# Will this change to a Trainium2 kernel pass its check?

The kernel runs 4 model parts in a row (falcon, t5enc, olmo, t5dec) on the 8 cores of one Trainium2 chip. It is written with Tile and Bass and kept as a source tree under src/, which a build step joins into one file. The check builds it, runs it in the instruction-level simulator with the race detector on, and compares the outputs with a reference. The source before the change passes.

## The change

~~~diff
--- a/src/common/plan.py
+++ b/src/common/plan.py
@@ -29,13 +29,13 @@
     "kc": _all(CROSS, 4 * KB),
     "vc": _all(CROSS + 4 * KB, 4 * KB),
     "ht": _at((HT, 24, "start e_attn"), (HT, 8, "e_out o_qkv")),
-    "ht2": _at((HT + 24 * KB, 8, "start e_in"), (HT + 8 * KB, 16, "e_out o_qkv")),
+    "ht2": _at((HT + 24 * KB, 8, "start e_in"), (HT + 8 * KB, 16, "e_out o_out")),
     "xt": _at((HT + 24 * KB, 8, "o_in o_mlp"), (HT + 24 * KB, 8, "d_in d_mlp")),
-    "mixf": _at((HT, 8, "o_attn o_out"), (HT, 4, "d_self d_cross")),
-    "yf": _at((HT + 8 * KB, 8, "o_out o_mlp"), (HT + 4 * KB, 4, "d_self d_mlp")),
-    "x1t": _at((HT + 16 * KB, 8, "o_out d_in")),
+    "mixf": _at((HT, 8, "o_attn o_attn"), (HT, 4, "d_self d_cross")),
+    "yf": _at((WORK, 8, "o_out o_out"), (HT + 16 * KB, 8, "o_mlp o_mlp"), (HT + 4 * KB, 4, "d_self d_mlp")),
+    "x1t": _at((HT, 8, "o_out d_in")),
     "hidf": _at((Y, 24, "o_mlp o_mlp"), (Y, 12, "d_mlp d_mlp")),
-    "hidf2": _at((HT, 8, "o_mlp o_mlp")),
+    "hidf2": _at((HT + 8 * KB, 8, "o_mlp o_mlp")),
     "squared": _at((QKV + 9 * KB, 4, "o_out o_out"), (ROWS, 4, "o_mlp d_mlp")),
     "squares": _at((QKV + 13 * KB, 2, "o_out o_out"), (ROWS + 4 * KB, 2, "o_mlp d_mlp")),
     "scale": _at((QKV + 15 * KB, 1, "o_out o_out"), (ROWS + 6 * KB, 1, "o_mlp d_mlp")),
@@ -69,7 +69,7 @@
     "ysend": _at((Y + 16 * KB, 8, "start o_out")),
     "yrecv": _at((Y, 16, "f_attn o_out")),
     "stream": _all(STREAM, TOP - STREAM),
-    "early": _at((WORK, 24, "f_mlp e_qkv"), (WORK, 24, "e_mlp o_qkv"), (WORK, 24, "o_out o_mlp")),
+    "early": _at((WORK, 24, "f_mlp e_qkv"), (WORK, 24, "e_mlp o_qkv"), (WORK + 8 * KB, 16, "o_out o_mlp")),
     "late": _at((WORK + 24 * KB, 8, "f_mlp e_in"), (HT + 12 * KB, 4, "d_cross d_mlp")),
 }
 def check():
--- a/src/common/stream.py
+++ b/src/common/stream.py
@@ -67,8 +67,14 @@
         self.live = [u for u in self.live if u.key not in keys]
         self._pump()
     def _pump(self):
-        while self.waiting and not any(self.waiting[0].meets(u) for u in self.live):
-            self._start(self.waiting.pop(0))
+        stuck, waiting, self.waiting = False, self.waiting, []
+        for unit in waiting:
+            if unit.spot == "stream":
+                stuck = stuck or any(unit.meets(u) for u in self.live)
+            if stuck and unit.spot == "stream":
+                self.waiting.append(unit)
+            else:
+                self._start(unit)
     def _start(self, unit):
         shape, source = list(unit.source.shape), unit.source
         tile = unit.k.put(unit.spot, shape, BF, unit.lo)
--- a/src/olmo/config.py
+++ b/src/olmo/config.py
@@ -16,7 +16,7 @@
     yield "w_o", by_row(w("w_o")), "tiles", "stream"
     yield from [(*run, "tiles", "stream") for run in up_runs(ins)[:4]]
 def late_loads(ins):
-    yield from [(*run, "tiles", spot) for run, spot in zip(up_runs(ins)[4:], ["early"] * 3 + ["extra"])]
+    yield from [(*run, "tiles", spot) for run, spot in zip(up_runs(ins)[4:], ["early", "early", "stream", "extra"])]
     yield from down_loads(ins["olmo_w_down"], TILES)
 def up_runs(ins):
     gate, up = (runs(name, by_row(ins["olmo_" + name]), RUN) for name in ("w_gate", "w_up"))
--- a/src/olmo/layer.py
+++ b/src/olmo/layer.py
@@ -27,15 +27,15 @@
     yield fork(Side(publish.steps(k, x, OLMO, k.outs[1], "y1_main"), True))
     yield idle(columns.FLIGHT)
     k = k.at("o_out", HIGH)
+    late(k)
     outs = [k.arena.bank(bank, [P, c.TOKENS], F32) for bank in HIGH[:2]]
     for m, out in enumerate(outs):
         yield busy(columns.project(k, k.stream.use("olmo.w_o"), mixed, out[:], m))
     k.stream.done("olmo.w_o")
-    yield join(before[0])
     x1t = k.put("x1t", [P, KT, c.TOKENS], BF)
     yield from add_normed(k, xt, outs, vecs["g_a2"], x1t)
+    yield join(before[0])
     k = k.at("o_mlp", HIGH)
-    late(k)
     weights = Runs(k.stream, "olmo.w_gate", c.RUN), Runs(k.stream, "olmo.w_up", c.RUN), lambda i, r, j: k.stream.use(f"olmo.w_down{i}").tiles[0][:, r, j, :]
     mlp = WideGlu(k, ACT.Silu, c.TILES, x1t, *weights, [("hidf", 0), ("hidf", 8192), ("hidf", 16384), ("hidf2", 0)])
     yield from mlp.up(join(before[1]), lambda m: m % 2 and k.stream.done(f"olmo.w_gate{m // 2}", f"olmo.w_up{m // 2}"))
~~~

## Review

The diff moves yf, x1t, hidf2 and early and changes the stage spans of ht2 and mixf in src/common/plan.py, with intervals named by stages. Which byte offsets do WORK, HT, QKV, Y and the other tiles have, and how does the plan check overlaps?

~~~text
$ cat -n src/common/plan.py | sed -n '1,80p'
1	KB = 1024
2	STAGES = (
3	    "start f_in f_qkv f_attn f_out f_mlp e_in e_qkv e_attn e_out e_mlp "
4	    "o_in o_qkv o_attn o_out o_mlp d_in d_self d_cross d_mlp"
5	).split()
6	CONST, ROWS, CROSS, HT, QKV, WORK, Y, STREAM, TOP = (n * KB for n in (0, 6, 26, 34, 66, 82, 123, 147, 207))
7	def _all(offset, size):
8	    return [(offset, size, "start", "d_mlp")]
9	def _at(*places):
10	    return [(offset, int(size * KB), *when.split()) for offset, size, when in places]
11	def _attn(offset, size):
12	    return _at(*((offset, size, when) for when in ("f_attn f_out", "e_attn e_out", "o_attn o_attn", "d_self d_cross")))
13	def _heads(offset, small):
14	    return _at((offset, 4, "f_qkv f_out"), (offset, 4, "e_qkv e_out"), (small, 1, "o_qkv o_attn"), (small, 1, "d_self d_cross"))
15	SPOTS = {
16	    "ident": _all(CONST, 256),
17	    "sel": _all(CONST + 256, 2048),
18	    "pick": _all(CONST + 2304, 128),
19	    "ones": _all(CONST + 2432, 256),
20	    "causal": _all(CONST + 2688, 512),
21	    "eps": _all(CONST + 3200, 32),
22	    "vecs": _all(CONST + 3232, 992),
23	    "onesf": _all(CONST + 4224, 512),
24	    "stat": _all(CONST + 4736, 1408),
25	    "x": _at((ROWS, 8, "start o_out")),
26	    "xn": _at((ROWS + 8 * KB, 4, "start o_out")),
27	    "hown": _at((ROWS + 12 * KB, 4, "start o_out")),
28	    "yrow": _at((ROWS + 16 * KB, 4, "start o_out")),
29	    "kc": _all(CROSS, 4 * KB),
30	    "vc": _all(CROSS + 4 * KB, 4 * KB),
31	    "ht": _at((HT, 24, "start e_attn"), (HT, 8, "e_out o_qkv")),
32	    "ht2": _at((HT + 24 * KB, 8, "start e_in"), (HT + 8 * KB, 16, "e_out o_qkv")),
33	    "xt": _at((HT + 24 * KB, 8, "o_in o_mlp"), (HT + 24 * KB, 8, "d_in d_mlp")),
34	    "mixf": _at((HT, 8, "o_attn o_out"), (HT, 4, "d_self d_cross")),
35	    "yf": _at((HT + 8 * KB, 8, "o_out o_mlp"), (HT + 4 * KB, 4, "d_self d_mlp")),
36	    "x1t": _at((HT + 16 * KB, 8, "o_out d_in")),
37	    "hidf": _at((Y, 24, "o_mlp o_mlp"), (Y, 12, "d_mlp d_mlp")),
38	    "hidf2": _at((HT, 8, "o_mlp o_mlp")),
39	    "squared": _at((QKV + 9 * KB, 4, "o_out o_out"), (ROWS, 4, "o_mlp d_mlp")),
40	    "squares": _at((QKV + 13 * KB, 2, "o_out o_out"), (ROWS + 4 * KB, 2, "o_mlp d_mlp")),
41	    "scale": _at((QKV + 15 * KB, 1, "o_out o_out"), (ROWS + 6 * KB, 1, "o_mlp d_mlp")),
42	    "own": _at((QKV, 1, "o_out o_out"), (ROWS + 8 * KB, 1, "o_mlp d_mlp")),
43	    "own2": _at((ROWS + 9 * KB, 2, "d_in d_mlp")),
44	    "extra": _at((WORK + 28 * KB, 8, "o_out o_mlp")),
45	    "temp": _at((WORK + 24 * KB, 4, "o_out o_out"), (ROWS + 12 * KB, 4, "o_mlp d_in")),
46	    "orow": _at((ROWS + 16 * KB, 4, "d_in d_mlp")),
47	    "h": _at((WORK + 24 * KB, 4, "d_in d_mlp")),
48	    "qt": _heads(QKV, QKV + 9 * KB),
49	    "kt": _heads(QKV + 4 * KB, QKV + 10 * KB),
50	    "v": _heads(QKV + 8 * KB, QKV + 11 * KB),
51	    "vt": _at((QKV + 12 * KB, 4, "f_qkv f_out"), (QKV + 12 * KB, 4, "e_qkv e_qkv")),
52	    "hid": _at((QKV, 12, "f_mlp f_mlp"), (QKV, 4, "e_mlp e_mlp"), (QKV, 4, "o_mlp o_mlp"), (QKV, 4, "d_mlp d_mlp")),
53	    "hid2": _at((QKV + 12 * KB, 4, "f_mlp e_in"), (QKV + 4 * KB, 5, "e_mlp o_out")),
54	    "memt": _at((WORK, 16, "start f_qkv")),
55	    "memt2": _at((Y, 16, "start f_qkv")),
56	    "mrow": _at((QKV, 16, "start f_in")),
57	    "s": _attn(WORK, 8),
58	    "p": _attn(WORK + 8 * KB, 4),
59	    "pt": _attn(WORK + 12 * KB, 4),
60	    "mix": _attn(WORK + 16 * KB, 1),
61	    "mixt": _at(*((WORK + 20 * KB, 4, when) for when in ("f_attn f_out", "e_attn e_out", "o_attn o_attn", "d_self d_cross"))),
62	    "band": _at((WORK + 24 * KB, 16, "start f_out"), (WORK + 24 * KB, 12, "e_qkv e_out")),
63	    "rope": _at((WORK + 24 * KB, 8, "o_in o_qkv")),
64	    "turned": _at((WORK + 32 * KB, 4, "o_qkv o_qkv")),
65	    "spin": _at((QKV + 12 * KB, 4, "o_qkv o_qkv")),
66	    "junk": _at((QKV, 1, "o_qkv o_qkv")),
67	    "brow": _at((WORK + 40 * KB, 1, "start e_in")),
68	    "gate": _at(*((WORK + 36 * KB, 4, when) for when in ("e_mlp o_out", "o_mlp d_mlp"))),
69	    "ysend": _at((Y + 16 * KB, 8, "start o_out")),
70	    "yrecv": _at((Y, 16, "f_attn o_out")),
71	    "stream": _all(STREAM, TOP - STREAM),
72	    "early": _at((WORK, 24, "f_mlp e_qkv"), (WORK, 24, "e_mlp o_qkv"), (WORK, 24, "o_out o_mlp")),
73	    "late": _at((WORK + 24 * KB, 8, "f_mlp e_in"), (HT + 12 * KB, 4, "d_cross d_mlp")),
74	}
75	def check():
76	    at = {s: i for i, s in enumerate(STAGES)}
77	    live = [(name, o, o + n, at[a], at[b]) for name, spots in SPOTS.items() for o, n, a, b in spots]
78	    for i, (name, lo, hi, a, b) in enumerate(live):
79	        assert lo % 32 == 0 and hi <= TOP and a <= b, name
80	        for other, lo2, hi2, a2, b2 in live[:i]:
~~~

The plan gives WORK 82 KB, HT 34 KB and stream 147 to 207 KB; its lines show a pairwise loop over stage spans, cut before the overlap test. The diff hunk in src/olmo/layer.py moves late(k) and join(before[0]): which tiles are used around them, and at what stage are they placed?

~~~text
$ cat -n src/olmo/layer.py | sed -n '1,80p'
1	from src.common import columns, publish, show
2	from src.common.attention import Attention
3	from src.common.chains import Side, busy, fork, idle, join
4	from src.common.dims import ACT, ALU, BF, F32, KT, P
5	from src.common.parts import OLMO
6	from src.common.plan import HIGH, LOW, AttentionBanks
7	from src.common.renew import as_is
8	from src.common.stream import Runs
9	from src.common.wide_glu import WideGlu
10	from src.olmo import qkv
11	from src.olmo import config as c
12	MAIN_HIGH = AttentionBanks((4, 5), (6,), 7, ())
13	def main(k, x, before, vecs, late, later):
14	    k = k.at("o_in", HIGH, "main")
15	    xt = yield from as_is(k, x, OLMO)
16	    gain, turns = qkv.parameters(k)
17	    k = k.at("o_qkv", HIGH)
18	    q, keys, v = yield from qkv.steps(k, xt, gain, turns)
19	    k.stream.done("olmo.w_q", "olmo.w_k", "olmo.w_v")
20	    k = k.at("o_attn", HIGH)
21	    mixt = k.put("mixt", [P, 2, c.TOKENS], BF)
22	    def done(qb, flat):
23	        k.copy(mixt[:, :, qb * P : (qb + 1) * P], flat[:])
24	    heads = Attention(k, MAIN_HIGH, c.HEAD, q, keys, v, lambda qb: qb + 1, lambda h, qb: k.consts.causal[:, (1 - qb) * P :], c.SCALE, done)
25	    yield from heads.steps(OLMO.blocks)
26	    mixed = columns.gather(k, "mixf", mixt[:])
27	    yield fork(Side(publish.steps(k, x, OLMO, k.outs[1], "y1_main"), True))
28	    yield idle(columns.FLIGHT)
29	    k = k.at("o_out", HIGH)
30	    outs = [k.arena.bank(bank, [P, c.TOKENS], F32) for bank in HIGH[:2]]
31	    for m, out in enumerate(outs):
32	        yield busy(columns.project(k, k.stream.use("olmo.w_o"), mixed, out[:], m))
33	    k.stream.done("olmo.w_o")
34	    yield join(before[0])
35	    x1t = k.put("x1t", [P, KT, c.TOKENS], BF)
36	    yield from add_normed(k, xt, outs, vecs["g_a2"], x1t)
37	    k = k.at("o_mlp", HIGH)
38	    late(k)
39	    weights = Runs(k.stream, "olmo.w_gate", c.RUN), Runs(k.stream, "olmo.w_up", c.RUN), lambda i, r, j: k.stream.use(f"olmo.w_down{i}").tiles[0][:, r, j, :]
40	    mlp = WideGlu(k, ACT.Silu, c.TILES, x1t, *weights, [("hidf", 0), ("hidf", 8192), ("hidf", 16384), ("hidf2", 0)])
41	    yield from mlp.up(join(before[1]), lambda m: m % 2 and k.stream.done(f"olmo.w_gate{m // 2}", f"olmo.w_up{m // 2}"))
42	    y = k.at("d_in").put("xt", [P, KT, c.TOKENS], BF)
43	    later(k)
44	    last = Side(block(k.at("o_mlp", LOW), mlp, 1, x1t, y, vecs))
45	    yield from block(k, mlp, 0, x1t, y, vecs, last)
46	    return y, last
47	def block(k, mlp, b, x1t, y, vecs, then=None):
48	    tokens = slice(b * P, (b + 1) * P)
49	    outs = [k.arena.bank(bank, [P, P], F32) for bank in k.banks[:2]]
50	    yield from mlp.down([out[:] for out in outs], tokens)
51	    if then:
52	        yield fork(then)
53	    else:
54	        k.stream.done(*(f"olmo.w_down{i}" for i in range(4)))
55	    yield from add_normed(k, x1t[:, :, tokens], outs, vecs["g_m2"], y[:, :, tokens])
56	def add_normed(k, x, outs, gain, out):
57	    n = out.shape[-1]
58	    own = k.put("own", [P, 2, n], BF)
59	    both = k.put("squared", [P, 2, n], F32, skip=2048)
60	    for m in range(2):
61	        k.act.copy(both[:, m, :], outs[m][:])
62	        k.dve.tensor_scalar(out=own[:, m, :], in0=outs[m][:], scalar1=gain[:, m : m + 1], scalar2=None, op0=ALU.mult)
63	    squares = columns.own_squares(k, both[:], k.banks[3])
64	    full, every = columns.gather(k, "yf", own[:], squares)
65	    yield idle(columns.FLIGHT, True)
66	    scale = columns.spread_scale(k, every, k.banks[2], c.EPS)
67	    columns.scaled_sum(k, out, x, full, scale)
68	    yield idle(2.0)
~~~

The plan lines did not show what orders two tiles on the same bytes. The diff hunk rewrites _pump in src/common/stream.py: how are units placed, started, waited for and finished there, and what does meets test?

~~~text
$ cat -n src/common/stream.py | sed -n '1,80p'
1	from src.common import plan
2	from src.common.arena import size_of
3	from src.common.dims import BF, P
4	from src.common.loads import SHORT, burst
5	UNIT = 8 * plan.KB
6	SEMS = 12
7	class Weight:
8	    def __init__(self, cut, per_unit):
9	        self.cut, self.per_unit, self.tiles = cut, per_unit, []
10	    def of(self, kt, lo):
11	        return self.tiles[kt // self.per_unit if self.cut == "tiles" else lo // self.per_unit]
12	    def part(self, kt, lo, hi):
13	        if self.cut == "tiles":
14	            return self.tiles[kt // self.per_unit][:, kt % self.per_unit, lo:hi]
15	        unit = lo // self.per_unit
16	        return self.tiles[unit][:, kt, lo - unit * self.per_unit : hi - unit * self.per_unit]
17	class Runs:
18	    def __init__(self, stream, name, width):
19	        self.run, self.width = (lambda i: stream.use(f"{name}{i}")), width
20	    def part(self, kt, lo, hi):
21	        return self.run(lo // self.width).part(kt, lo % self.width, lo % self.width + hi - lo)
22	    def of(self, kt, lo):
23	        return self.run(lo // self.width).of(kt, lo % self.width)
24	def runs(name, view, width):
25	    return [(f"{name}{i}", view[:, :, lo : lo + width]) for i, lo in enumerate(range(0, view.shape[2], width))]
26	class Unit:
27	    def __init__(self, key, k, source, spot, lo, hi, after):
28	        self.key, self.k, self.source, self.spot, self.lo, self.hi, self.after = key, k, source, spot, lo, hi, after
29	    def meets(self, other):
30	        return self.spot == other.spot and self.lo < other.hi and other.lo < self.hi
31	class Stream:
32	    def __init__(self, k, queue):
33	        self.k, self.queue = k, queue
34	        self.room = plan.SPOTS["stream"][0][1]
35	        self.head, self.turn = 0, 0
36	        self.weights, self.missing, self.waiting, self.live = {}, {}, [], []
37	        self.sems = [k.tc.alloc_semaphore(f"stream{i}") for i in range(SEMS)]
38	    def send(self, k, loads, after=None):
39	        skips = {}
40	        for key, source, cut, spot in loads:
41	            if spot == "rewind":
42	                self.head, spot = 0, "stream"
43	            _, k_tiles, n = source.shape[0], source.shape[1], source.shape[-1]
44	            count, size = (k_tiles, n) if cut == "tiles" else (n, k_tiles)
45	            per_unit = count if len(source.shape) == 4 else min(count, UNIT // (size * size_of(BF)))
46	            self.weights[key] = Weight(cut, per_unit)
47	            for lo in range(0, count, per_unit):
48	                hi = min(lo + per_unit, count)
49	                view = source[:, lo:hi] if cut == "tiles" else source[:, :, lo:hi]
50	                place = spot(lo // per_unit) if callable(spot) else spot
51	                self.waiting.append(Unit(key, k, view, place, *self._bytes(view, place, skips), after))
52	                self.missing[key] = self.missing.get(key, 0) + 1
53	        self._pump()
54	    def _bytes(self, view, spot, skips):
55	        size = size_of(BF)
56	        for n in view.shape[1:]:
57	            size *= n
58	        if spot == "stream":
59	            if self.head + size > self.room:
60	                self.head = 0
61	            lo, self.head = self.head, self.head + size
62	        else:
63	            lo = skips.get(spot, 0)
64	            skips[spot] = lo + size
65	        return lo, lo + size
66	    def done(self, *keys):
67	        self.live = [u for u in self.live if u.key not in keys]
68	        self._pump()
69	    def _pump(self):
70	        while self.waiting and not any(self.waiting[0].meets(u) for u in self.live):
71	            self._start(self.waiting.pop(0))
72	    def _start(self, unit):
73	        shape, source = list(unit.source.shape), unit.source
74	        tile = unit.k.put(unit.spot, shape, BF, unit.lo)
75	        if len(shape) == 4:
76	            moves = [(tile[:, :, j, :], source[:, :, j, :]) for j in range(shape[2])]
77	        elif source.ap[1][0] == shape[2] or shape[2] * size_of(BF) <= SHORT:
78	            moves = [(tile[:], source)]
79	        else:
80	            moves = [(tile[:, j, :], source[:, j, :]) for j in range(shape[1])]
~~~

Lines 69 to 71 show that the old pump checked meets for every spot, and the changed pump skips it for spots other than stream; line 35 of src/olmo/layer.py puts x1t after the project calls on mixed at lines 31 to 32. What does the rest of the file do with semaphores, the queue and unit order in _start?

~~~text
$ cat -n src/common/stream.py | sed -n '80,125p'
80	            moves = [(tile[:, j, :], source[:, j, :]) for j in range(shape[1])]
81	        self.load(tile, moves, SHORT, unit.after)
82	        self.weights[unit.key].tiles.append(tile)
83	        self.missing[unit.key] -= 1
84	        self.live.append(unit)
85	    def load(self, tile, moves, most=SHORT, after=None):
86	        sem = self.sems[self.turn % SEMS]
87	        self.turn += 1
88	        burst(self.k, self.queue, sem, [tile], moves, most, after)
89	    def has(self, key):
90	        return self.missing.get(key) == 0
91	    def use(self, key):
92	        assert self.has(key), f"{key} is used before its bytes came free"
93	        return self.weights[key]
94	def by_channel(w):
95	    return w[:, :].rearrange("(p k) n -> p k n", p=P)
96	def by_row(w):
97	    return w[:, :].rearrange("(k p) n -> p k n", p=P)
~~~

In src/common/stream.py the moves are built per unit. Line 2 of src/common/stream.py imports from src/common/arena.py, and k.put places units: what does a put over bytes of an older tile do about its readers?

~~~text
$ cat -n src/common/arena.py | sed -n '1,80p'
1	from src.common import plan
2	class Arena:
3	    def __init__(self, sbuf, psum):
4	        plan.check()
5	        self.sbuf, self.psum, self.count = sbuf, psum, 0
6	    def _name(self, spot):
7	        self.count += 1
8	        return f"{spot}_{self.count}"
9	    def put(self, stage, spot, shape, dtype, skip=0):
10	        at = plan.STAGES.index(stage)
11	        for offset, size, a, b in plan.SPOTS[spot]:
12	            if plan.STAGES.index(a) <= at <= plan.STAGES.index(b):
13	                break
14	        else:
15	            raise ValueError(f"{spot} is not live in {stage}")
16	        columns = size_of(dtype)
17	        for n in shape[1:]:
18	            columns *= n
19	        assert skip + columns <= size, f"{spot}: {shape} at {skip} takes more than {size} bytes"
20	        return self.sbuf.tile(list(shape), dtype, name=self._name(spot), offset=offset + skip)
21	    def bank(self, bank, shape, dtype):
22	        return self.psum.tile(list(shape), dtype, name=self._name("bank"), offset=bank * 2 * plan.KB)
23	class Ring:
24	    def __init__(self, take, places):
25	        self.take, self.places, self.turn = take, places, 0
26	    def next(self, shape, dtype):
27	        place = self.places[self.turn % len(self.places)]
28	        self.turn += 1
29	        return self.take(place, shape, dtype)
30	def size_of(dtype):
31	    return {"float32": 4, "bfloat16": 2, "int32": 4}[str(dtype).split(".")[-1]]
~~~

In src/common/arena.py the tile is placed at a fixed offset only, and in src/common/stream.py tiles are appended to a key in start order (line 82), so a key with mixed spots could be reordered. Which lines across src/ give loads their spots, and which send or finish units?

~~~text
$ grep -rnE '"early"|"late"|"extra"|"rewind"|"stream"|stream\.(send|done|load|use|has)|lambda (u|i|n)\b|\blater?\(|mrow"|"hid2"' src
src/schedule.py:24:    send = lambda here, prefix, loads, after=None: k.stream.send(here, [(f"{prefix}.{key}", *rest) for key, *rest in loads], after)
src/schedule.py:29:    slots = k.slots("mrow", 4096, 4)
src/common/heads_out.py:7:        self.rows = PartialRows(k, part, mixt, lambda i, slot: mixt[:, i, SLOTS[slot] * P : (SLOTS[slot] + 1) * P], w, 2, take, bias, bias_tiles)
src/common/stream.py:19:        self.run, self.width = (lambda i: stream.use(f"{name}{i}")), width
src/common/stream.py:34:        self.room = plan.SPOTS["stream"][0][1]
src/common/stream.py:41:            if spot == "rewind":
src/common/stream.py:42:                self.head, spot = 0, "stream"
src/common/stream.py:58:        if spot == "stream":
src/common/plan.py:44:    "extra": _at((WORK + 28 * KB, 8, "o_out o_mlp")),
src/common/plan.py:53:    "hid2": _at((QKV + 12 * KB, 4, "f_mlp e_in"), (QKV + 4 * KB, 5, "e_mlp o_out")),
src/common/plan.py:56:    "mrow": _at((QKV, 16, "start f_in")),
src/common/plan.py:71:    "stream": _all(STREAM, TOP - STREAM),
src/common/plan.py:72:    "early": _at((WORK, 24, "f_mlp e_qkv"), (WORK, 24, "e_mlp o_qkv"), (WORK, 24, "o_out o_mlp")),
src/common/plan.py:73:    "late": _at((WORK + 24 * KB, 8, "f_mlp e_in"), (HT + 12 * KB, 4, "d_cross d_mlp")),
src/common/vectors.py:18:        at = lambda n, i: (row[32 * n + i : 32 * n + i + 1, :], self.k.ins[names[i]][n * BANK : (n + 1) * BANK].unsqueeze(0))
src/common/glu.py:23:        lhs = lambda i, slot: self.hid[:, i, (slot - first) * P : (slot - first + 1) * P]
src/t5dec/config.py:14:        yield name, by_channel(ins["t5dec_" + name]), "tiles", "stream"
src/t5dec/config.py:18:        yield name, by_row(w(name)), "tiles", "stream"
src/t5dec/config.py:22:        yield key, source, cut, "late"
src/t5dec/layer.py:26:    k.stream.done("t5dec.w_q", "t5dec.w_k", "t5dec.w_v")
src/t5dec/layer.py:32:    k.stream.done("t5dec.w_o")
src/t5dec/layer.py:34:    late(k)
src/t5dec/layer.py:37:    k.stream.done("t5dec.w_cq", "t5dec.w_co")
src/t5dec/layer.py:39:    use = k.stream.use
src/t5dec/layer.py:40:    mlp = WideGlu(k, ACT.Gelu_apprx_tanh, c.TILES, h, use("t5dec.w_gate"), use("t5dec.w_up"), lambda i, r, j: use(f"t5dec.w_down{i}").tiles[0][:, r, j, :], [("hidf", 0), ("hidf", 4096), ("hidf", 8192)])
src/t5dec/layer.py:57:        cost = columns.project(k, k.stream.use("t5dec." + name), h, psum[:], m)
src/t5dec/layer.py:62:    v, w, out = k.put("v", [P, 1, HEADS_DIM], BF), k.stream.use("t5dec.w_v"), k.ring(HIGH[2:]).next([P, HEADS_DIM], F32)
src/t5dec/layer.py:76:        cost = columns.project(k, k.stream.use("t5dec." + name), mixed, out[:], m)
src/t5dec/memory.py:11:        k.stream.load(row, [(row[:], k.ins["t5dec_mem"][b * P : (b + 1) * P, :])], LONG)
src/t5dec/memory.py:28:    w_k, banks = k.stream.use("t5dec.w_ck"), k.ring((0, 1, 2))
src/t5dec/memory.py:29:    at = lambda i, tokens: memt[i // 8][:, i % 8, tokens]
src/t5dec/memory.py:37:    k.stream.done("t5dec.w_ck")
src/t5dec/memory.py:38:    yield until(lambda: k.stream.has("t5dec.w_cv"))
src/t5dec/memory.py:39:    w_v = k.stream.use("t5dec.w_cv")
src/t5dec/memory.py:45:    k.stream.done("t5dec.w_cv")
src/olmo/config.py:15:        yield name, by_row(w(name)), "tiles", "early"
src/olmo/config.py:16:    yield "w_o", by_row(w("w_o")), "tiles", "stream"
src/olmo/config.py:17:    yield from [(*run, "tiles", "stream") for run in up_runs(ins)[:4]]
src/olmo/config.py:19:    yield from [(*run, "tiles", spot) for run, spot in zip(up_runs(ins)[4:], ["early"] * 3 + ["extra"])]
src/olmo/config.py:27:        yield f"w_down{i}", view[:, :, lo : min(lo + 2, tiles), :], "tiles", "stream"
(79 lines in all)
~~~

main in src/olmo/layer.py takes before, late and later from its caller. What does src/schedule.py pass for them, and in which order does it send the loads?

~~~text
$ cat -n src/schedule.py | sed -n '1,80p'
1	from concourse import mybir
2	from src.common.chains import Driver, Side
3	from src.common.consts import Consts
4	from src.common.dims import BF, HEADS_DIM, P
5	from src.common.kernel import Kernel
6	from src.common.vectors import Vectors
7	from src.falcon import config as falcon_config
8	from src.falcon import layer as falcon
9	from src.olmo import config as olmo_config
10	from src.olmo import layer as olmo
11	from src.t5dec import config as t5dec_config
12	from src.t5dec import layer as t5dec
13	from src.t5dec import memory
14	from src.t5enc import bias
15	from src.t5enc import config as t5enc_config
16	from src.t5enc import layer as t5enc
17	ORDERED = {mybir.EngineType.PE, mybir.EngineType.Activation, mybir.EngineType.DVE, mybir.EngineType.Pool}
18	def run(tc, ins, outs):
19	    with tc.sbuf_pool(name="arena", bufs=1) as sbuf, tc.psum_pool(name="banks", bufs=1) as psum, tc.manual_schedule(engines=ORDERED):
20	        driver = Driver()
21	        driver.run(program(Kernel(tc, ins, outs, sbuf, psum)))
22	def program(k):
23	    ins = k.ins
24	    send = lambda here, prefix, loads, after=None: k.stream.send(here, [(f"{prefix}.{key}", *rest) for key, *rest in loads], after)
25	    k.consts, k.vectors = Consts(k), Vectors(k)
26	    k.sends, k.receives = k.slots("ysend", 4096, 2), k.at("f_attn").slots("yrecv", 8192, 2)
27	    k.shared.update(kc=k.put("kc", [P, 2, t5dec_config.MEMORY], BF), vc=k.put("vc", [P, memory.BLOCKS, HEADS_DIM], BF))
28	    own = falcon.inputs(k.at("f_in"))
29	    slots = k.slots("mrow", 4096, 4)
30	    first = memory.rows_in(k, range(4), slots)
31	    keys, values = t5dec_config.memory_loads(ins)
32	    send(k, "t5dec", [keys])
33	    others = memory.rows_in(k, range(4, memory.BLOCKS), slots)
34	    first_loads = list(falcon_config.loads(ins))
35	    send(k, "falcon", first_loads[:3])
36	    load = k.vectors.load
37	    enc_vecs, olmo_vecs, dec_vecs = load("t5enc", "g_a g_m"), load("olmo", "g_a2 g_m2"), load("t5dec", "g_a g_c g_m", True)
38	    flat = bias.skewed(k)
39	    def soon():
40	        k.vectors.start(k.pool)
41	        bias.skew(k, flat)
42	    def in_qkv():
43	        after = k.shared["last section"]
44	        send(k, "t5dec", [values], after)
45	        send(k, "falcon", first_loads[3:], after)
46	    def in_falcon(here):
47	        after = k.shared["last section"]
48	        send(here, "falcon", falcon_config.late_loads(ins), after)
49	        send(here, "t5enc", t5enc_config.loads(ins), after)
50	    def in_t5enc(here):
51	        send(here, "olmo", olmo_config.loads(ins), k.shared["last section"])
52	    def in_olmo(here):
53	        send(here, "olmo", olmo_config.late_loads(ins))
54	    def in_decoder(here):
55	        send(here, "t5dec", t5dec_config.loads(ins))
56	    y, tail = yield from falcon.main(k, *own, Side(memory.steps(k, first + others)), soon, in_qkv, in_falcon)
57	    y, tail = yield from t5enc.main(k, y, tail, flat, enc_vecs, in_t5enc)
58	    y, last = yield from olmo.main(k, y, tail, olmo_vecs, in_olmo, in_decoder)
59	    yield from t5dec.main(k, y, last, dec_vecs, lambda here: send(here, "t5dec", t5dec_config.late_loads(ins)))
~~~

The grep stopped at 40 of 79 lines; in src/schedule.py the olmo late loads are sent without after (line 53), the loads of olmo with a last section (line 51), and tail becomes before in olmo.main. Which sizes and spots do all the olmo loads have?

~~~text
$ cat -n src/olmo/config.py | sed -n '1,45p'
1	from src.common.dims import CORES, HEADS_DIM
2	from src.common.shards import spec
3	from src.common.stream import by_row, runs
4	TOKENS, BLOCKS, HEAD, HIDDEN = 256, 2, 128, 8192
5	HEADS = HEADS_DIM // HEAD
6	OWN_HIDDEN = HIDDEN // CORES
7	TILES = OWN_HIDDEN // 128
8	EPS = 1e-6
9	SCALE = 0.088388348
10	RUN = 256
11	SHARDS = spec("olmo", columns="w_q w_k w_v w_o w_gate w_up w_down", vector="g_qn g_kn g_a2 g_m2")
12	def loads(ins):
13	    w = lambda name: ins["olmo_" + name]
14	    for name in ("w_q", "w_k", "w_v"):
15	        yield name, by_row(w(name)), "tiles", "early"
16	    yield "w_o", by_row(w("w_o")), "tiles", "stream"
17	    yield from [(*run, "tiles", "stream") for run in up_runs(ins)[:4]]
18	def late_loads(ins):
19	    yield from [(*run, "tiles", spot) for run, spot in zip(up_runs(ins)[4:], ["early"] * 3 + ["extra"])]
20	    yield from down_loads(ins["olmo_w_down"], TILES)
21	def up_runs(ins):
22	    gate, up = (runs(name, by_row(ins["olmo_" + name]), RUN) for name in ("w_gate", "w_up"))
23	    return [run for both in zip(gate, up) for run in both]
24	def down_loads(w, tiles):
25	    view = w[:, :].rearrange("(r j p) n -> p r j n", r=CORES, j=tiles)
26	    for i, lo in enumerate(range(0, tiles, 2)):
27	        yield f"w_down{i}", view[:, :, lo : min(lo + 2, tiles), :], "tiles", "stream"
~~~

Line 57 of src/schedule.py hands tail and in_t5enc, whose send is line 51, to the encoder: at which stage does src/t5enc/layer.py call it, which units are done by then, and what do the tails in before still run?

~~~text
$ cat -n src/t5enc/layer.py | sed -n '14,93p'
14	MAIN_HIGH = AttentionBanks((4, 0), (6, 2), 7, HIGH)
15	def main(k, x, before, flat, vecs, late):
16	    k = k.at("e_in", HIGH, "main")
17	    ht = yield from normed(k, x, FALCON_MAIN, norms.rms_norm, c.EPS, vecs["g_a"])
18	    yield join(before)
19	    k = k.at("e_qkv", HIGH)
20	    yield fork(Side(publish.steps(k, x, FALCON_MAIN, k.outs[0], "y0_main"), True))
21	    band = bias.band(k, flat)
22	    qkv = Qkv(k)
23	    yield from qkv.steps(k, ht)
24	    k.stream.done("t5enc.w_q", "t5enc.w_k", "t5enc.w_v")
25	    k = k.at("e_attn", HIGH)
26	    mixt, x1 = k.put("mixt", [P, 2, c.TOKENS], BF), k.put("x", [P, D], F32)
27	    def attention(here, part, banks):
28	        out = HeadsOut(here, part, mixt, here.stream.use("t5enc.w_o"), residual.add_to(here, x, x1), here.ring(banks.proj))
29	        return out, Attention(here, banks, c.HEAD, qkv.q, qkv.keys, qkv.v, lambda qb: c.BLOCKS, lambda h, qb: bias.of_block(band, h, qb), 1.0, out.done)
30	    out, heads = attention(k, ENC_MAIN, MAIN_HIGH)
31	    yield from heads.steps(ENC_MAIN.blocks)
32	    y = k.shared["y1"] = k.put("yrow", [P, D], BF)
33	    down = Side(tail_down(k))
34	    after = Side(tail_mlp(k, x1, vecs, down))
35	    adds = Side(tail_adds(k, after))
36	    before = Side(tail_attention(k, attention, adds))
37	    yield fork(before)
38	    k = k.at("e_out", HIGH[2:])
39	    yield from out.rest(HIGH, k.ring())
40	    ht = yield from normed(k, x1, ENC_MAIN, norms.rms_norm, c.EPS, vecs["g_m"])
41	    yield join(before)
42	    k = k.at("e_mlp", HIGH)
43	    main_mlp = mlp(k, ht, ENC_MAIN, "hid", x1, y)
44	    for i, step in enumerate(main_mlp.up()):
45	        yield step
46	        if i == 0:
47	            late(k)
48	    yield join(adds)
49	    yield from main_mlp.down()
50	    yield from main_mlp.rows.finish(main_mlp.banks)
51	    return y, (after, down)
52	def mlp(k, ht, part, spot, x1, y):
53	    weights = *(Runs(k.stream, f"t5enc.{name}", c.RUN) for name in ("w_gate", "w_up")), k.stream.use("t5enc.w_down")
54	    return glu.Glu(k, ACT.Gelu_apprx_tanh, TILES, ht, part, spot, residual.add_to(k, x1, y), weights)
55	def tail_attention(k, attention, adds):
56	    k = k.at("e_out", LOW, "tail")
57	    out, heads = attention(k, ENC_TAIL, TAIL_LOW)
58	    yield from heads.steps(ENC_TAIL.blocks)
59	    yield from out.flush()
60	    k.stream.done("t5enc.w_o")
61	    k.shared["tail"] = out
62	    yield fork(adds)
63	def tail_adds(k, after):
64	    k = k.at("e_out", LOW, "tail")
65	    yield from k.shared["tail"].rest(LOW, k.ring())
66	    yield fork(after)
67	def tail_mlp(k, x1, vecs, down):
68	    k = k.at("e_out", LOW, "tail")
69	    ht = yield from normed(k, x1, ENC_TAIL, norms.rms_norm, c.EPS, vecs["g_m"], None, "ht2")
70	    k = k.at("e_mlp", LOW)
71	    both = k.shared["tail mlp"] = mlp(k, ht, ENC_TAIL, "hid2", x1, k.shared["y1"])
72	    yield from both.up(lambda m: k.stream.done(f"t5enc.w_gate{m}", f"t5enc.w_up{m}"))
73	    yield fork(down)
74	def tail_down(k):
75	    mlp = k.shared["tail mlp"]
76	    yield from mlp.down()
77	    k.stream.done("t5enc.w_down")
78	    yield from mlp.rows.finish(mlp.banks)
79	    yield fork(Side(publish.steps(k.at("e_mlp", LOW, "publish"), k.shared["y1"], ENC_TAIL, k.outs[1], "y1_tail", lambda: "decoder" in k.shared), True))
~~~

The encoder shows before[0] as tail_mlp, whose ht2 reads are emitted up to that join, and before[1] as tail_down; the olmo runs send g3 to the stream. The gather calls in olmo fill mixf and yf: which lines of src/common/columns.py define gather, its waits and its remote writes?

~~~text
$ grep -rnE 'def |gather|exchange|remote|wait|sem' src/common/columns.py
3:from src.common.exchange import LANES
6:def gather(k, spot, own, squares=None, skip=0):
14:    with k.tc.collective(replica_groups=GROUP, shared_outs=outs, sems=len(outs), stream=(k.channel, "columns", k.lanes[0] % LANES)) as cc:
15:        inc = cc.remote_dma_broadcast_einops(full[:], own.rearrange("p m t -> p (m t)"), remote_sem=cc.sems[0], repeat="R p f -> S p R f")
17:            cc.remote_dma_broadcast_einops(every[:], squares, remote_sem=cc.sems[1], repeat="R p f -> S (R p) f")
18:            cc.wait_inc(cc.sems[1], inc, acquire=[every[:]])
19:        cc.wait_inc(cc.sems[0], inc, acquire=[full[:]])
22:def spread(k, spot, skip, own):
26:    with k.tc.collective(replica_groups=GROUP, shared_outs=[full[:]], sems=1, stream=(k.channel, "columns", k.lanes[0] % LANES)) as cc:
27:        inc = cc.remote_dma_broadcast_einops(full[:], own.rearrange("p m t -> p (m t)"), remote_sem=cc.sems[0], repeat="R p f -> S p R f")
28:        cc.wait_inc(cc.sems[0], inc, acquire=[full[:]])
30:def project(k, w, full, out, m):
33:def own_squares(k, x, bank):
41:def spread_scale(k, every, bank, eps):
46:def root(k, sums, eps):
50:def full_scale(k, x, bank, eps):
57:def scaled(k, out, x, scale, parts=4):
62:def scaled_sum(k, out, base, x, scale):
~~~

src/common/columns.py line 14 opens gather as a tc.collective with shared_outs, stream, and waits on counts in lines 18 and 19. Do the docs speak of shared_outs, or of peers released before they write there?

~~~text
$ grep -rnE 'shared_outs|peer.{0,40}(ready|released|written)|(handshake|barrier).{0,60}(collective|peer|core)' docs
(library or docs, not printed)
~~~

Plan lines 34 to 36 now place x1t under the decoder's mixf, and in_falcon sends may start early units sooner. Where do decoder and falcon join, enter these stages and send?

~~~text
$ grep -rnE 'join\(|at\("[fd]_(mlp|self|in|out|cross|attn)"|late\(|(tiles|cut|columns)", "?(early|late)|, "(early|late)"|until\(|gather\(|mixed|"(stream|rewind)" if' src
src/schedule.py:26:    k.sends, k.receives = k.slots("ysend", 4096, 2), k.at("f_attn").slots("yrecv", 8192, 2)
src/schedule.py:28:    own = falcon.inputs(k.at("f_in"))
src/common/proj.py:13:def accumulate(k, out, pairs):
src/common/publish.py:9:        yield until(when)
src/common/columns.py:6:def gather(k, spot, own, squares=None, skip=0):
src/common/columns.py:31:    accumulate(k, out, [(w.part(kt, m * P, (m + 1) * P), full[:, kt, :]) for kt in range(KT)])
src/common/columns.py:38:    accumulate(k, out[:], [(k.consts.ones[:, 0:1], sq[:, m, :]) for m in range(2)])
src/common/columns.py:55:    accumulate(k, out[:], [(k.consts.ones[:], sq[:, kt, :]) for kt in range(KT)])
src/common/attention.py:10:        self.shifts, self.probs, self.ready, self.total, self.out, self.mixed = {}, {}, {}, {}, {}, []
src/common/attention.py:18:            while self.mixed:
src/common/attention.py:19:                self._hand_on(self.mixed.pop())
src/common/attention.py:25:        self._hand_on(self.mixed.pop())
src/common/attention.py:57:            self.mixed.append((qb, mix))
src/common/attention.py:58:    def _hand_on(self, mixed):
src/common/attention.py:59:        k, (qb, mix) = self.k, mixed
src/common/show.py:6:        yield until(lambda: after.done)
src/common/chains.py:5:def until(test):
src/common/chains.py:9:def join(side):
src/t5dec/config.py:22:        yield key, source, cut, "late"
src/t5dec/layer.py:13:    k = k.at("d_in", HIGH, "main")
src/t5dec/layer.py:21:    k = k.at("d_self", HIGH)
src/t5dec/layer.py:30:    yield fork(Side(show.steps(k.at("d_cross", LOW), y, k.outs[2], range(2), last)))
src/t5dec/layer.py:31:    yield join(last)
src/t5dec/layer.py:33:    k = k.at("d_cross", HIGH)
src/t5dec/layer.py:34:    late(k)
src/t5dec/layer.py:38:    k = k.at("d_mlp", HIGH)
src/t5dec/layer.py:71:    mixed = columns.gather(k, "mixf", mixt[:])
src/t5dec/layer.py:76:        cost = columns.project(k, k.stream.use("t5dec." + name), mixed, out[:], m)
src/t5dec/layer.py:81:    full, every = columns.gather(k, "yf", own[:], squares)
src/t5dec/memory.py:34:            proj.accumulate(k, out[:], [(w_k.part(i, m * P, (m + 1) * P), at(i, tokens)) for i in range(KT)])
src/t5dec/memory.py:38:    yield until(lambda: k.stream.has("t5dec.w_cv"))
src/t5dec/memory.py:42:        proj.accumulate(k, out[:], [(at(i, slice(b * P, (b + 1) * P)), w_v.part(i, 0, HEADS_DIM)) for i in range(KT)])
src/build.py:108:            self.edits.append((n.lineno, n.col_offset, n.end_col_offset, "global " + ", ".join(self.prefix + x for x in n.names)))
src/build.py:198:    text = "\n".join(out) + "\n"
src/olmo/config.py:15:        yield name, by_row(w(name)), "tiles", "early"
src/olmo/layer.py:26:    mixed = columns.gather(k, "mixf", mixt[:])
src/olmo/layer.py:32:        yield busy(columns.project(k, k.stream.use("olmo.w_o"), mixed, out[:], m))
src/olmo/layer.py:34:    yield join(before[0])
src/olmo/layer.py:38:    late(k)
src/olmo/layer.py:41:    yield from mlp.up(join(before[1]), lambda m: m % 2 and k.stream.done(f"olmo.w_gate{m // 2}", f"olmo.w_up{m // 2}"))
(61 lines in all)
~~~

The grep shows the decoder entering d_self at line 21 of src/t5dec/layer.py and joining last at line 31, with a mixf gather in a helper at line 71; it does not show the call order of that helper, and it did not list the falcon layer. Those two points stay open. Does the changed kernel pass the check?

## Verdict

1. The change moves join(before[0]) behind add_normed, sends the late loads at o_out, moves x1t, yf, hidf2 and early, and lets units outside stream pass a stuck stream unit.
2. ht2 (HT+8 to HT+24 KB) was read by tail_mlp before the old join. It may now be read during o_out, where x1t takes HT to HT+8 and yf takes WORK to WORK+8. yf at HT+16 and hidf2 at HT+8 come in o_mlp, after the join.
3. x1t covers mixf, but both projects (olmo/layer.py lines 31 to 32) are emitted before that put.
4. Peers write yf over WORK. gather lists its outputs in shared_outs (columns.py line 14).
5. The early pair starts at WORK+8, over mixt. The gather that reads mixt is emitted first (line 26), and olmo.w_q, w_k and w_v are done at line 19.
6. Stream units keep their order, since stuck stays set. Each olmo key that was read has one spot, so the jump does not reorder its tiles. That the slot of g3 is free before use is likely, not proven.
7. Open: falcon's early starts, and the risk that weighs most: mixf of d_self now lies over x1t, which block 1 reads until last is joined (t5dec/layer.py line 31). Its reads are likely emitted before that put.

Forecast: passes.

## The check

~~~text
tile_stack_falcon_t5_olmo_t5dec_b.py: 46 modules, 1732 lines
Relative error of output 0 in the simulator: 5.224e-03
Relative error of output 1 in the simulator: 6.659e-03
Relative error of output 2 in the simulator: 7.666e-03
Relative error of output 3 in the simulator: 8.632e-03
1 passed
~~~

## What the pass rests on

The run passed, so the open points did not fire; why is not shown. The candidates are the put of x1t after project has read mixf, and yf at WORK clear of ht2. What does Tile do with a read of an older tile once a tile on the same bytes was requested?

~~~text
$ grep -rnE 'overlap|releas|offset=|deadlock' docs/trainium-docs/programming-models/02-tile.md
(library or docs, not printed)
~~~

The join in src/olmo/layer.py rests on when sides advance, set in src/common/chains.py: how does the driver there advance and join them?

~~~text
$ cat -n src/common/chains.py | sed -n '1,80p'
1	def busy(us, small=False):
2	    return "busy", us, small
3	def idle(us, small=False):
4	    return "idle", us, small
5	def until(test):
6	    return "until", test, False
7	def fork(side):
8	    return "fork", side, False
9	def join(side):
10	    return "join", side, False
11	class Side:
12	    def __init__(self, steps, small=False):
13	        self.steps, self.small = steps, small
14	        self.ready, self.done, self.test = 0.0, False, always
15	def always():
16	    return True
17	class Driver:
18	    def __init__(self):
19	        self.now, self.chains, self.lost = 0.0, [], 0.0
20	    def run(self, steps):
21	        self.chains.append(Side(steps))
22	        while live := [c for c in self.chains if not c.done]:
23	            live = [c for c in live if c.test()]
24	            ready = [c for c in live if c.ready <= self.now]
25	            if ready:
26	                self._advance(min(ready, key=lambda c: not c.small))
27	            else:
28	                soonest = min(c.ready for c in live)
29	                self.lost, self.now = self.lost + soonest - self.now, soonest
30	    def _advance(self, chain):
31	        chain.test = always
32	        try:
33	            what, value, chain.small = next(chain.steps)
34	        except StopIteration:
35	            chain.done = True
36	            return
37	        if what == "busy":
38	            self.now += value
39	        elif what == "idle":
40	            chain.ready = self.now + value
41	        elif what == "until":
42	            chain.test = value
43	        elif what == "fork":
44	            value.ready = self.now
45	            self.chains.append(value)
46	        else:
47	            self._finish(value)
48	    def _finish(self, chain):
49	        while not chain.done:
50	            assert chain.test(), "joined chain waits for what comes after the join"
51	            self.now = max(self.now, chain.ready)
52	            self._advance(chain)
~~~

The guide (02-tile.md line 48) says of tiles placed with offset= that the first write of one waits until those written before on its bytes were used for the last time. With late(k) first in o_out, olmo.w_gate2 is started before yf, so the new early offset keeps them apart. Which assertion enforces that in src/common/plan.py, beside the moved lines?

~~~text
$ cat -n src/common/plan.py | sed -n '70,95p'
70	    "yrecv": _at((Y, 16, "f_attn o_out")),
71	    "stream": _all(STREAM, TOP - STREAM),
72	    "early": _at((WORK, 24, "f_mlp e_qkv"), (WORK, 24, "e_mlp o_qkv"), (WORK + 8 * KB, 16, "o_out o_mlp")),
73	    "late": _at((WORK + 24 * KB, 8, "f_mlp e_in"), (HT + 12 * KB, 4, "d_cross d_mlp")),
74	}
75	def check():
76	    at = {s: i for i, s in enumerate(STAGES)}
77	    live = [(name, o, o + n, at[a], at[b]) for name, spots in SPOTS.items() for o, n, a, b in spots]
78	    for i, (name, lo, hi, a, b) in enumerate(live):
79	        assert lo % 32 == 0 and hi <= TOP and a <= b, name
80	        for other, lo2, hi2, a2, b2 in live[:i]:
81	            assert hi <= lo2 or hi2 <= lo or b < a2 or b2 < a, f"{name} and {other} share bytes"
82	LOW, HIGH = (0, 1, 2, 3), (4, 5, 6, 7)
83	class AttentionBanks:
84	    def __init__(self, scores, probs, mix, proj):
85	        self.scores, self.probs, self.mix, self.proj = scores, probs, mix, proj
86	WIDE = AttentionBanks((0, 2), (4, 5), 6, (7,))
87	TAIL_HIGH = AttentionBanks((4, 6), (2,), 3, HIGH)
88	TAIL_LOW = AttentionBanks((0, 2), (4,), 5, LOW)
~~~

Line 81 of src/common/plan.py asserts that no two places share bytes in a common stage, so it would refuse early and yf together before Tile sees them. The patch exempts that pair. If the early offset goes back to WORK, does the kernel fail through the overlap of the two?

The offset WORK + 8 KB keeps the early weights clear of yf at WORK to WORK + 8 KB in o_out. late(k) now starts olmo.w_gate2 before add_normed gathers into yf, and mlp.up reads that weight only after x1t is made from yf. At offset WORK, yf's first write should wait for the last read of olmo.w_gate2, while that read comes behind work on x1t, which waits for yf. Tile's scheduler should find this cycle at the build. The assertion in check is exempted for this pair alone.

~~~diff
--- a/src/common/plan.py
+++ b/src/common/plan.py
@@ -69,7 +69,7 @@
     "ysend": _at((Y + 16 * KB, 8, "start o_out")),
     "yrecv": _at((Y, 16, "f_attn o_out")),
     "stream": _all(STREAM, TOP - STREAM),
-    "early": _at((WORK, 24, "f_mlp e_qkv"), (WORK, 24, "e_mlp o_qkv"), (WORK + 8 * KB, 16, "o_out o_mlp")),
+    "early": _at((WORK, 24, "f_mlp e_qkv"), (WORK, 24, "e_mlp o_qkv"), (WORK, 16, "o_out o_mlp")),
     "late": _at((WORK + 24 * KB, 8, "f_mlp e_in"), (HT + 12 * KB, 4, "d_cross d_mlp")),
 }
 def check():
@@ -78,7 +78,7 @@
     for i, (name, lo, hi, a, b) in enumerate(live):
         assert lo % 32 == 0 and hi <= TOP and a <= b, name
         for other, lo2, hi2, a2, b2 in live[:i]:
-            assert hi <= lo2 or hi2 <= lo or b < a2 or b2 < a, f"{name} and {other} share bytes"
+            assert hi <= lo2 or hi2 <= lo or b < a2 or b2 < a or {name, other} == {"early", "yf"}, f"{name} and {other} share bytes"
 LOW, HIGH = (0, 1, 2, 3), (4, 5, 6, 7)
 class AttentionBanks:
     def __init__(self, scores, probs, mix, proj):
~~~

A deadlock at the build is likely: Tile's scheduler should report a wait for a tile slot, with the yf gather in olmo's add_normed waiting for olmo.w_gate2 in the early slot.

~~~text
tile_stack_falcon_t5_olmo_t5dec_b.py: 46 modules, 1732 lines
E   concourse.bass_interp.DeadlockException: Deadlock detected!
E   Tile stream_1008_7602 (needed by I-11482, InstRemoteWaitInc from src/common/loads.py:4) is waiting for a slot of tag 'offset=191488 bytes=8192 bufs=1 align_bytes=32' of pool 'arena' (bufs=1); all of that tag's slots are held by stream_547_3986.
E   Tile stream_1009_7607 (needed by I-11487, InstRemoteWaitInc from src/common/loads.py:4) is waiting for a slot of tag 'offset=199680 bytes=8192 bufs=1 align_bytes=32' of pool 'arena' (bufs=1); all of that tag's slots are held by stream_802_5797.
E   Tile stream_1011_7619 (needed by I-11497, InstRemoteWaitInc from src/common/loads.py:4) is waiting for a slot of tag 'offset=158720 bytes=8192 bufs=1 align_bytes=32' of pool 'arena' (bufs=1); all of that tag's slots are held by stream_930_6859.
E   Tile stream_1012_7625 (needed by I-11502, InstRemoteWaitInc from src/common/loads.py:4) is waiting for a slot of tag 'offset=166912 bytes=8192 bufs=1 align_bytes=32' of pool 'arena' (bufs=1); all of that tag's slots are held by stream_950_7028.
E   Tile yf_948_7019 (needed by I-7022, InstRemoteDMABroadcastHostgenTriggerAnt from src/common/columns.py:14) is waiting for a slot of tag 'offset=83968 bytes=8192 bufs=1 align_bytes=32' of pool 'arena' (bufs=1); all of that tag's slots are held by early_937_6956.
E   Tile stream_974_7284 (needed by I-11365, InstRemoteWaitInc from src/common/loads.py:4) is waiting for a slot of tag 'offset=183296 bytes=8192 bufs=1 align_bytes=32' of pool 'arena' (bufs=1); live tiles on the bytes of that tag's free slots: stream_545_3976, stream_546_3981.
E   Tile stream_1065_8437 (needed by I-11631, InstRemoteWaitInc from src/common/loads.py:4) is waiting for a slot of tag 'offset=150528 bytes=8192 bufs=1 align_bytes=32' of pool 'arena' (bufs=1); all of that tag's slots are held by stream_1010_7613.
E   Tile stream_1040_8107 (needed by I-11611, InstRemoteWaitInc from src/common/loads.py:4) is waiting for a slot of tag 'offset=175104 bytes=8192 bufs=1 align_bytes=32' of pool 'arena' (bufs=1); all of that tag's slots are held by stream_957_7125.
E   If the tiles on a line above must be live at the same time, raise bufs= for their tag or give some of them another tag.
E   If tiles on the same bytes must be live at the same time, give one of them other bytes, for example with offset= or a larger ring window.
Core 0 deadlocked waiting for tile slot stream_1008_7602 (space=SB, bytes=1048576, tag=Some("offset=191488 bytes=8192 bufs=1 align_bytes=32_arena_95")) in I-11482
Core 0 deadlocked waiting for tile slot stream_1009_7607 (space=SB, bytes=1048576, tag=Some("offset=199680 bytes=8192 bufs=1 align_bytes=32_arena_95")) in I-11487
Core 0 deadlocked waiting for tile slot stream_1011_7619 (space=SB, bytes=1048576, tag=Some("offset=158720 bytes=8192 bufs=1 align_bytes=32_arena_95")) in I-11497
Core 0 deadlocked waiting for tile slot stream_1012_7625 (space=SB, bytes=1048576, tag=Some("offset=166912 bytes=8192 bufs=1 align_bytes=32_arena_95")) in I-11502
Core 0 deadlocked waiting for tile slot yf_948_7019 (space=SB, bytes=1048576, tag=Some("offset=83968 bytes=8192 bufs=1 align_bytes=32_arena_95")) in I-7022
Core 0 deadlocked waiting for tile slot stream_974_7284 (space=SB, bytes=1048576, tag=Some("offset=183296 bytes=8192 bufs=1 align_bytes=32_arena_95")) in I-11365
Core 0 deadlocked waiting for tile slot stream_1065_8437 (space=SB, bytes=1048576, tag=Some("offset=150528 bytes=8192 bufs=1 align_bytes=32_arena_95")) in I-11631
Core 0 deadlocked waiting for tile slot stream_1040_8107 (space=SB, bytes=1048576, tag=Some("offset=175104 bytes=8192 bufs=1 align_bytes=32_arena_95")) in I-11611
(cores stuck: [0]; every core's waits and its program are in check.log)
1 failed
~~~

## Why

In src/olmo/layer.py, late(k) now starts olmo.w_gate2 before add_normed gathers into yf, and mlp.up reads that weight only after x1t is made from yf. By 02-tile.md, the first write of a tile placed with offset= waits for the last use of tiles written earlier on its bytes. In the changed plan, early starts at WORK + 8 KB in o_out, clear of yf. With early back at WORK and check() exempting the pair, the build deadlocked: yf_948_7019 waited for a slot held by early_937_6956. The runs do not isolate the later join(before[0]), x1t on mixf's bytes, or the changed _pump. In the two versions that passed, yf and early had separate bytes in o_out; the one with shared bytes and the early load ahead of the gather deadlocked at the build.

Read before the verdict: src/common/plan.py:1-80, src/olmo/layer.py:1-80, src/common/stream.py:1-80, src/common/stream.py:80-125, src/common/arena.py:1-80, src/schedule.py:1-80, src/olmo/config.py:1-45, src/t5enc/layer.py:14-93.
